# Will this change to a Trainium2 kernel pass its check?

The kernel runs 3 model parts in a row (vitl, musicgen, llama1b) on the 8 cores of one Trainium2 chip. It is written with Tile and Bass and kept as a source tree under src/, which a build step joins into one file. The check builds it, runs it in the instruction-level simulator with the race detector on, and compares the outputs with a reference. The source before the change passes.

## The change

~~~diff
--- a/src/schedule.py
+++ b/src/schedule.py
@@ -127,7 +127,7 @@
     mg_prepare.scale(k, m, "wk", "g_a", range(4))
     consts.fill(k, 3, 3, v.wo[:, 0:512])
     out[0].sums()
-    k.stream.some(4, "load_w2", behind=[first.recv[1]], depth=3)
+    k.stream.some(2, "load_w2", behind=[first.recv[1]], depth=3)
     consts.fill(k, 2, 3, v.wo[:, 0:512])
     out[0].scales()
     consts.fill(k, 2, 3, v.wo[:, 0:512])
@@ -167,7 +167,7 @@
     mg_prepare.scale(k, m, "cq", "g_c")
     merging.some(3, 0)
     own[0].sums()
-    k.stream.some(5, "load_w3", behind=[first.recv[1]], depth=3)
+    k.stream.some(2, "load_w3", behind=[first.recv[1]], depth=3)
     consts.fill(k, 2, 3)
     own[0].scales()
     consts.fill(k, 2, 3)
@@ -196,21 +196,21 @@
     cross[0].open()
     cross[0].sums()
     fold.products(k, "mg_fold_m", mg_prepare.products(m, "mlp"), 3)
-    k.stream.some(4, "load_w4", behind=[first.recv[1]], depth=3)
+    k.stream.some(2, "load_w4", behind=[first.recv[1]], depth=3)
     cross[0].scales()
     fold.biases(k, "mg_fold_m_out", mg_prepare.products(m, "mlp"), 3)
     cross[0].normalize()
     cross[0].leave()
     x.normed(first)
+    mg_prepare.scale(k, m, "up", "g_m", range(5))
     mg_attn.divide(k, m, 1)
     mg_attn.turn(k, m, 1)
     mg_attn.weigh(k, m, 1)
     mg_attn.project(k, m, 1)
     x.scatter_half(second)
-    mg_prepare.scale(k, m, "up", "g_m")
+    mg_prepare.scale(k, m, "up", "g_m", range(5, 8))
     cross[0].low()
     consts.preload(k, F.Gelu_apprx_tanh)
-    merging.some(3, 0)
     mg_mlp.up(k, m, 0)
     k.stream.some(9, "load_c5", behind=[first.hT])
     seen()
@@ -228,9 +228,9 @@
     result.sums()
     llama_rows.leave(k, l)
     x.gather(4, l.odd, l.xT)
+    merging.some(len(merging.units), 0)
     mg_cross.query(k, m, 1)
     mg_cross.peaks(k, m, 1)
-    merging.some(len(merging.units), 0)
     mg_cross.divide(k, m, 1)
     mg_cross.turn(k, m, 1)
     mg_cross.weigh(k, m, 1)
~~~

## Review

The change cuts three stream takes, splits one scale step, drops one merging step and moves another in src/schedule.py. What do lines 220 to 290 order around the merging steps, mg_cross and later streams?

~~~text
$ cat -n src/schedule.py | sed -n '220,290p'
220	    own[1].sums()
221	    own[1].scales()
222	    own[1].normalize()
223	    own[1].leave()
224	    x.normed(second)
225	    own[1].low()
226	    result.open()
227	    consts.preload(k, F.Exp)
228	    result.sums()
229	    llama_rows.leave(k, l)
230	    x.gather(4, l.odd, l.xT)
231	    mg_cross.query(k, m, 1)
232	    mg_cross.peaks(k, m, 1)
233	    merging.some(len(merging.units), 0)
234	    mg_cross.divide(k, m, 1)
235	    mg_cross.turn(k, m, 1)
236	    mg_cross.weigh(k, m, 1)
237	    llama_rows.gain(k, l)
238	    mg_cross.project(k, m, 1)
239	    x.scatter_half(second)
240	def llama1b(k, v, m, l, merging, outs):
241	    x, (first, second) = k.x, k.half
242	    cross, result = mg_own.cross(k, 1), mg_own.result(k, 1)
243	    llama_gate.gate(k, l, 0)
244	    k.stream.some(len(k.stream.parts), "load_last", behind=[l.xT], depth=4)
245	    store_half(k, outs[0], 0, first.rows)
246	    llama_rows.root(k, l)
247	    consts.preload(k, F.Silu)
248	    cross.open()
249	    llama_gate.gate(k, l, 1)
250	    llama_rows.scale(k, l)
251	    llama_gate.gate(k, l, 2)
252	    llama_gate.hidden(k, l, 0)
253	    cross.sums()
254	    llama_gate.gate(k, l, 3)
255	    llama_gate.hidden(k, l, 1)
256	    cross.scales()
257	    llama_gate.hidden(k, l, 2)
258	    llama_gate.hidden(k, l, 3)
259	    cross.normalize()
260	    cross.leave()
261	    x.normed(second)
262	    consts.preload(k, F.Gelu_apprx_tanh)
263	    cross.low()
264	    k.pool_after(l.hidT[3])
265	    x.gather_rows(6, first.top, first.rows1, 24)
266	    seen = x.gather_rows(7, v.y[1], second.rows, 24, hold=True)
267	    llama_down.down(k, l, (0, 1, 2))
268	    mg_mlp.up(k, m, 1)
269	    llama_down.down(k, l, (3,))
270	    for q in (0, 1):
271	        x.scatter(q, l.send[q], l.recv[q])
272	    store_half(k, outs[1], 0, first.rows1)
273	    mg_mlp.down(k, m, 1)
274	    seen()
275	    x.scatter_half(second)
276	    llama_down.own(k, l)
277	    x.gather_rows(4, l.y, l.all, 12)
278	    store_half(k, outs[0], 1, second.rows)
279	    result.open()
280	    for at in (0, 48):
281	        k.nc.sync.dma_start(out=outs[2][at : at + 48, :], in_=l.all[at : at + 48, :])
282	    result.sums()
283	    x.gather_rows(7, second.top, second.rows1, 24)
284	    store_half(k, outs[1], 1, second.rows1, [k.nc.sync, k.nc.scalar])
~~~

The schedule lines name stream and merging without their code. Which lines of src/ define or use the stream's some, the merging units and the class behind them?

~~~text
$ grep -rnE 'def some|def spread|merging|\.units|stream\b|class Stream|class Spread|load_w[0-9]|load_c[0-9]' src
src/vitl/plan.py:3:from src.common.stream import behind_own
src/musicgen/plan.py:2:from src.common.stream import behind_own
src/schedule.py:6:from src.common.stream import LARGE, Stream
src/schedule.py:33:    k.stream = Stream(k)
src/schedule.py:43:    merging = llama_merge.Merging(k, l)
src/schedule.py:45:    out = vitl(k, v, m, l, merging)
src/schedule.py:46:    musicgen(k, v, m, l, merging, out)
src/schedule.py:47:    llama1b(k, v, m, l, merging, outs)
src/schedule.py:56:    k.stream.plan([*mine, *theirs[:9]])
src/schedule.py:58:        k.stream.by_turns(both)
src/schedule.py:59:    k.stream.plan([*theirs[9:], *last[4:]])
src/schedule.py:60:    k.stream.some(3, "load_first")
src/schedule.py:73:    k.stream.some(12, "load_entry", behind=[second.hT])
src/schedule.py:75:def vitl(k, v, m, l, merging):
src/schedule.py:93:    k.stream.some(3, "load_w1", behind=[first.recv[1]], depth=3)
src/schedule.py:114:    k.stream.some(7, "load_c2", behind=[first.hT])
src/schedule.py:130:    k.stream.some(4, "load_w2", behind=[first.recv[1]], depth=3)
src/schedule.py:145:def musicgen(k, v, m, l, merging, out):
src/schedule.py:151:    k.stream.some(7, "load_c3", behind=[first.hT])
src/schedule.py:168:    merging.some(3, 0)
src/schedule.py:170:    k.stream.some(5, "load_w3", behind=[first.recv[1]], depth=3)
src/schedule.py:179:    merging.some(3, 0)
src/schedule.py:181:    merging.some(2, 0)
src/schedule.py:186:    k.stream.some(7, "load_c4", behind=[first.hT])
src/schedule.py:188:    merging.some(2, 1)
src/schedule.py:199:    k.stream.some(4, "load_w4", behind=[first.recv[1]], depth=3)
src/schedule.py:213:    merging.some(3, 0)
src/schedule.py:215:    k.stream.some(9, "load_c5", behind=[first.hT])
src/schedule.py:233:    merging.some(len(merging.units), 0)
src/schedule.py:240:def llama1b(k, v, m, l, merging, outs):
src/schedule.py:244:    k.stream.some(len(k.stream.parts), "load_last", behind=[l.xT], depth=4)
src/common/owner.py:72:def spread(k, name, w, rows, sel, out):
src/common/stream.py:4:class Stream:
src/common/stream.py:13:    def some(self, n, name, behind=(), depth=DEPTH):
src/common/vectors.py:16:    def spread(self, bank):
src/common/vectors.py:45:    def spread(self, bank):
src/llama1b/merge.py:25:        self.units = [(w, j, side) for w in (p.gate, p.up) for j in range(4) for side in (0, 1)]
src/llama1b/merge.py:26:    def some(self, n, half):
src/llama1b/merge.py:27:        now, self.units = self.units[:n], self.units[n:]
src/llama1b/plan.py:2:from src.common.stream import behind_own
~~~

The grep put the stream in src/common/stream.py and the merging units in src/llama1b/merge.py: some at line 27 cuts the first n units off the list. How does Stream.some queue loads, and what do behind and depth make them wait for?

~~~text
$ cat -n src/common/stream.py | sed -n '1,70p'
1	RING = 12
2	RUN = 1024
3	DEPTH = 8
4	class Stream:
5	    def __init__(self, core):
6	        self.core, self.next, self.parts = core, 0, []
7	        self.ring = [core.tc.alloc_semaphore(f"load{i}") for i in range(RING)]
8	    def plan(self, loads):
9	        self.parts += [(tensor, *part) for tensor, source in loads for part in in_runs(tensor, source)]
10	    def by_turns(self, loads):
11	        parts = [[(tensor, *part) for part in in_runs(tensor, source)] for tensor, source in loads]
12	        self.parts += [part for turn in zip(*parts) for part in turn]
13	    def some(self, n, name, behind=(), depth=DEPTH):
14	        nc, core = self.core.nc, self.core
15	        if behind:
16	            with core.section(f"{name}_behind") as s:
17	                nc.sync.keepalive_nop([nc.sync.lower_ap(t[:]) for t in behind])
18	                s.sp(nc.sync.nop())
19	                s.until(s.sp, *behind)
20	        now, self.parts = self.parts[:n], self.parts[n:]
21	        done, under_way, raised = {}, [], {}
22	        with core.tc.tile_critical(name=name, done=done):
23	            for tensor, dst, src in now:
24	                sem = self.ring[self.next % RING]
25	                self.next += 1
26	                if len(under_way) == depth:
27	                    nc.sync.wait_ge(*under_way.pop(0))
28	                nc.sync.dma_start(out=dst, in_=src).then_inc(sem, 16)
29	                raised[sem] = raised.get(sem, 0) + 16
30	                under_way.append((sem, raised[sem]))
31	                done[(sem, raised[sem])] = [t[:] for t in core.tensors_of(tensor)]
32	def behind_own(w):
33	    return w.rearrange("(q p e) c -> p q (e c)", q=4, e=2)
34	def in_runs(tensor, src):
35	    dst = tensor[:]
36	    if len(dst.shape) == 3 and dst.shape[1] == 2 * src.shape[1]:
37	        dst = dst.rearrange("p (q e) c -> p q (e c)", e=2)
38	    if len(dst.shape) == 2:
39	        return [(dst, src)]
40	    rows, cols = dst.shape[1:]
41	    step = max(1, 1024 // cols)
42	    part = lambda x, j, at: x[:, j : min(j + step, rows), at : min(at + RUN, cols)]
43	    return [(part(dst, j, at), part(src, j, at)) for j in range(0, rows, step) for at in range(0, cols, RUN)]
~~~

Stream.some takes the next n parts in plan order onto nc.sync, so smaller takes can push later parts to a later section. A reader that stands ahead of its part is hazard one. What is the plan order in lines 1 to 60?

~~~text
$ cat -n src/schedule.py | sed -n '1,60p'
1	from concourse import mybir
2	from src.common import consts, fold
3	from src.common.core import Core
4	from src.common.exchange import Exchange
5	from src.common.ops import F
6	from src.common.stream import LARGE, Stream
7	from src.common.vectors import Gains
8	from src.common.work import Half
9	from src.llama1b import down as llama_down
10	from src.llama1b import gate as llama_gate
11	from src.llama1b import merge as llama_merge
12	from src.llama1b import rows as llama_rows
13	from src.llama1b.plan import Plan as LlamaPlan
14	from src.musicgen import attn as mg_attn
15	from src.musicgen import cross as mg_cross
16	from src.musicgen import mlp as mg_mlp
17	from src.musicgen import own as mg_own
18	from src.musicgen import prepare as mg_prepare
19	from src.musicgen.plan import Plan as MgPlan
20	from src.vitl import attn as vitl_attn
21	from src.vitl import enter as vitl_enter
22	from src.vitl import mlp as vitl_mlp
23	from src.vitl import own as vitl_own
24	from src.vitl.plan import Plan as VitlPlan
25	E = mybir.EngineType
26	def store_half(k, out, h, rows, engines=()):
27	    engines = engines or [k.nc.sync]
28	    for q in range(4):
29	        at = out[192 * h : 192 * h + 192, 256 * q : 256 * q + 256]
30	        engines[q % len(engines)].dma_start(out=at.rearrange("(r i) f -> i r f", i=24), in_=rows[32 * q : 32 * q + 24])
31	def run(tc, ins, outs):
32	    k = Core(tc, ins, outs)
33	    k.stream = Stream(k)
34	    k.half = [Half(k, h) for h in (0, 1)]
35	    v, m, l = VitlPlan(k), MgPlan(k), LlamaPlan(k)
36	    k.first, k.gains = Gains(k, "first", [*v.first, *l.gains]), Gains(k, "gains", [*v.gains, *m.gains])
37	    k.filler = m.wo[:, 0:512]
38	    k.x = Exchange(k, [l.xT, l.all, *(t for w in k.half for t in (*w.recv, w.hT, w.rows, w.rows1))])
39	    with tc.manual_schedule(engines={E.Activation, E.DVE, E.Pool, E.SP}):
40	        stages(k, v, m, l, outs)
41	    k.x.close()
42	def stages(k, v, m, l, outs):
43	    merging = llama_merge.Merging(k, l)
44	    enter(k, v, m, l)
45	    out = vitl(k, v, m, l, merging)
46	    musicgen(k, v, m, l, merging, out)
47	    llama1b(k, v, m, l, merging, outs)
48	def enter(k, v, m, l):
49	    x, (first, second) = k.x, k.half
50	    vitl_enter.load(k, v)
51	    k.first.load(k.nc.scalar)
52	    v.cols.load(k.nc.scalar)
53	    vitl_enter.load_biases(k, v)
54	    consts.build(k)
55	    mine, theirs, last = v.loads(), m.loads(), l.loads()
56	    k.stream.plan([*mine, *theirs[:9]])
57	    for both in (last[0:2], last[2:4]):
58	        k.stream.by_turns(both)
59	    k.stream.plan([*theirs[9:], *last[4:]])
60	    k.stream.some(3, "load_first")
~~~

The plan is vitl loads, the first nine musicgen loads, llama loads 0 to 3 by turns, then the rest. Which tensors, shapes and memory does the vitl plan give, so that parts can be counted?

~~~text
$ cat -n src/vitl/plan.py | sed -n '1,80p'
1	from src.common.norm import Moments
2	from src.common.ops import BF16, F32
3	from src.common.stream import behind_own
4	from src.common.vectors import Columns
5	class Plan:
6	    def __init__(self, k):
7	        a, ins = k.arena, k.ins
8	        i = self.ins = {n.removeprefix("vitl_"): ins[n] for n in ins if n.startswith("vitl_")}
9	        self.wq, self.wk, self.wv = (a.place(f"vitl_{n}", f"vitl_{n}", [128, 8, 128], BF16) for n in ("wq", "wk", "wv"))
10	        self.wo = a.place("vitl_wo", "vitl_wo", [128, 1024], BF16)
11	        self.up = a.place("vitl_up", "vitl_up", [128, 8, 512], BF16)
12	        self.down = a.place("vitl_down", "vitl_down", [128, 4, 1024], BF16)
13	        entry = lambda name, shape, dtype=BF16: a.place("vitl_entry", name, shape, dtype)
14	        self.y = [a.place("vitl_y", f"vitl_y{h}", [128, 256], BF16) for h in (0, 1)]
15	        self.xown = [entry(f"xown{h}", [96, 256]) for h in (0, 1)]
16	        self.scaled = [entry(f"xscaled{h}", [128, 192], F32) for h in (0, 1)]
17	        self.b_o, self.b_down = (a.place("const", f"vitl_{n}", [4, 256], BF16) for n in ("b_o", "b_down"))
18	        self.gate = [a.place("flipT", f"vitl_gate{m}", [128, 192], F32, at=768 * m) for m in range(4)]
19	        self.moments = Moments(k, "const", "mx", 2)
20	        self.first = [("g_a", i["g_a"][:]), ("b_a", i["b_a"][:])]
21	        self.gains = [("vitl_g_m", i["g_m"][:]), ("vitl_b_m", i["b_m"][:])]
22	        self.cols = Columns(k, "vitl", [(n, i[b][:].unsqueeze(0)) for n, b in (("bq", "b_q"), ("bk", "b_k"), ("bv", "b_v"), ("bup", "b_up"))])
23	        self.bup = a.place("const", "vitl_up_bias", [128, 4], F32)
24	        self.bgate = a.place("const", "vitl_gate_bias", [128, 4], F32)
25	    def loads(self):
26	        i = self.ins
27	        t = lambda n: behind_own(i[n][:, :])
28	        return [(self.wk, t("w_k")), (self.wq, t("w_q")), (self.wv, t("w_v")), (self.wo, i["w_o"][:, :]), (self.up, t("w_up")),
29	                (self.down, i["w_down"][:, :].rearrange("(m p) e -> p m e", p=128))]
~~~

Which tensors, shapes and memory does src/musicgen/plan.py give, and in what order do its loads come?

~~~text
$ cat -n src/musicgen/plan.py | sed -n '1,80p'
1	from src.common.ops import BF16, F32
2	from src.common.stream import behind_own
3	class Plan:
4	    def __init__(self, k):
5	        a, ins = k.arena, k.ins
6	        self.ins = {n.removeprefix("musicgen_"): ins[n] for n in ins if n.startswith("musicgen_")}
7	        self.wq, self.wk, self.wv, self.cq = (a.place(f"mg_{n}", f"mg_{n}", [128, 8, 128], BF16) for n in ("wq", "wk", "wv", "cq"))
8	        self.ck, self.cv = (a.place(f"mg_{n}", f"mg_{n}", [128, 6, 128], BF16) for n in ("ck", "cv"))
9	        self.wo, self.co = (a.place(f"mg_{n}", f"mg_{n}", [128, 1024], BF16) for n in ("wo", "co"))
10	        self.up = a.place("mg_up", "mg_up", [128, 8, 512], BF16)
11	        self.down = a.place("mg_down", "mg_down", [128, 4, 1024], BF16)
12	        self.mem = a.place("vitl_entry", "mem", [128, 768], BF16)
13	        self.memT = a.place("vitl_entry", "memT", [128, 6, 128], BF16)
14	        self.kT = a.place("heads", "mem_kT", [128, 128], BF16)
15	        self.v = a.place("heads", "mem_v", [128, 128], BF16)
16	        self.bias = a.place("const", "mg_bias", [128, 3], F32)
17	        self.cbias = a.place("const", "mg_cbias", [128, 1], F32)
18	        self.ubias = a.place("const", "mg_ubias", [128, 4], F32)
19	        self.zero = a.place("const", "mg_zero", [128, 1], F32)
20	        self.gains = [(n, self.ins[n][:]) for n in ("g_a", "b_a", "g_c", "b_c", "g_m", "b_m")]
21	    def loads(self):
22	        i = self.ins
23	        t = lambda n: behind_own(i[n][:, :])
24	        source = lambda n: i[n][:, :].rearrange("(p j) e -> p j e", j=6)
25	        return [(self.mem, i["mem"][:, :]), (self.ck, source("w_ck")), (self.cv, source("w_cv")),
26	                (self.wq, t("w_q")), (self.wk, t("w_k")), (self.wv, t("w_v")), (self.wo, i["w_o"][:, :]), (self.cq, t("w_cq")), (self.co, i["w_co"][:, :]),
27	                (self.up, t("w_up")), (self.down, i["w_down"][:, :].rearrange("(m p) e -> p m e", p=128))]
~~~

Which tensors, shapes and memory does src/llama1b/plan.py give, and in what order do its loads come?

~~~text
$ cat -n src/llama1b/plan.py | sed -n '1,80p'
1	from src.common.ops import BF16, F32
2	from src.common.stream import behind_own
3	from src.llama1b.config import ROWS
4	class Plan:
5	    def __init__(self, k):
6	        a, ins = k.arena, k.ins
7	        self.ins = {n.removeprefix("llama1b_"): ins[n] for n in ins if n.startswith("llama1b_")}
8	        pieces = lambda n, shape: [a.place(f"llama_{n}", f"llama_{n}{i}", shape, BF16, at=8192 * i) for i in range(4)]
9	        self.gate, self.up = pieces("gate", [128, 4, 1024]), pieces("up", [128, 4, 1024])
10	        self.down = pieces("down", [128, 2, 2048])
11	        hid = lambda name, shape, dtype=BF16: a.place("llama_hid", f"l_{name}", shape, dtype)
12	        many = lambda n, name, *spec: [hid(f"{name}{i}", *spec) for i in range(n)]
13	        self.hidT = many(4, "hidT", [128, 2, ROWS])
14	        self.g, self.u, self.act = (many(2, name, [128, 2, ROWS], F32) for name in ("g", "u", "act"))
15	        self.y = hid("y", [128, 512])
16	        self.odd = hid("odd", [128, ROWS])
17	        self.square, self.root = hid("square", [128, 8, ROWS]), hid("root", [ROWS, 2], F32)
18	        self.parts, self.scale = hid("parts", [ROWS, 2, ROWS]), hid("scale", [128, ROWS], F32)
19	        self.xg = many(2, "xg", [128, 4, ROWS])
20	        self.diag = a.place("all", "l_diag", [128, 2, 8, 128], BF16, at=0)
21	        self.xT = a.place("hT", "l_xT", [128, 8, 8, 12], BF16, at=0)
22	        w = k.half[0]
23	        self.send, self.recv = w.send, w.recv
24	        self.all = a.place("all", "l_all", [ROWS, 2048], BF16)
25	        g = self.ins["g_m"]
26	        self.gains = [("g0", g[0:1024]), ("g1", g[1024:2048])]
27	    def wide(self, name):
28	        w = self.ins[name]
29	        for half in (0, 1):
30	            rows = behind_own(w[1024 * half : 1024 * half + 1024, :])
31	            for q in (0, 2):
32	                yield rows[:, q : q + 2, :]
33	    def loads(self):
34	        rows = self.ins["w_down"][:, :].rearrange("(m p) e -> p m e", p=128)
35	        gate, up = (list(zip(t, self.wide(n))) for t, n in ((self.gate, "w_gate"), (self.up, "w_up")))
36	        return [w[i] for t in (0, 1) for w in (gate, up) for i in (t, t + 2)] + [(t, rows[:, 2 * i : 2 * i + 2, :]) for i, t in enumerate(self.down)]
~~~

Per in_runs, vitl gives parts 0 to 11, musicgen 12 to 20, llama 21 to 36, mg_up 37 to 40, mg_down 41 to 44; the llama gate and up parts are counted with the width 2048 of the destination as in_runs rearranges it, [128, 2, 2048], two runs of 1024 in each of two rows. Which tensors do merging units read and write?

~~~text
$ cat -n src/llama1b/merge.py | sed -n '1,60p'
1	from src.common.ops import F, LEFT, RIGHT
2	def diagonals(k, p):
3	    with k.section("llama_diag") as s:
4	        for a in (0, 1):
5	            for j in range(8):
6	                s.act(k.nc.scalar.activation(out=p.diag[:, a, j, :], in_=k.consts.ident[:], func=F.Copy, scale=k.first[f"g{a}"][:, j : j + 1]))
7	        s.until(s.act, p.diag, k.consts.ident, k.first.wide)
8	def merge(k, p, units, banks):
9	    nc = k.nc
10	    with k.section("llama_merge") as s:
11	        for i, (w, j, side) in enumerate(units):
12	            cols, upper, lower = (LEFT, RIGHT)[side], w[j // 4], w[2 + j // 4]
13	            bank = banks[i % len(banks)]
14	            if i >= len(banks):
15	                nc.tensor.wait_ge(s.act.sem, i + 1 - len(banks))
16	            for a, rows in enumerate((upper, lower)):
17	                ins = nc.tensor.matmul(bank[:], lhsT=p.diag[:, a, j, :], rhs=rows[:, j % 4, cols], start=a == 0, stop=a == 1)
18	            nc.scalar.wait_ge(s.pe.sem, s.pe(ins))
19	            s.act(nc.scalar.activation(out=upper[:, j % 4, cols], in_=bank[:], func=F.Copy))
20	        s.until(s.pe, p.diag, *k.tensors_of(*(w[2 + j // 4] for w, j, _ in units)))
21	        s.until(s.act, *k.tensors_of(*(w[j // 4] for w, j, _ in units)), *banks[: len(units)])
22	class Merging:
23	    def __init__(self, k, p):
24	        self.k, self.p = k, p
25	        self.units = [(w, j, side) for w in (p.gate, p.up) for j in range(4) for side in (0, 1)]
26	    def some(self, n, half):
27	        now, self.units = self.units[:n], self.units[n:]
28	        merge(self.k, self.p, now, self.k.half_banks(half))
~~~

The units have j below 4, so w[0] and w[2] of gate and up serve; line 188 takes units 8 and 9 and reads row 0 of up0 and up2, parts 29 and 30, while part 36, the last of up2, now comes at line 186. Under the new takes load_last carries parts 54 to 76. Which llama tensors does gate read at line 243, ahead of load_last?

~~~text
$ cat -n src/llama1b/gate.py | sed -n '1,60p'
1	from src.common.ops import A, F, group
2	from src.llama1b.config import ROWS
3	from src.llama1b.rows import by_core
4	def gate(k, p, g):
5	    bank = k.banks[g]
6	    with k.section(f"llama_gate{g}") as s:
7	        for i, (w, m) in enumerate((w, m) for w in (p.gate, p.up) for m in (2 * g, 2 * g + 1)):
8	            cols = slice(128 * m, 128 * m + 128)
9	            merged = [(w[0][:, j, cols], p.xT[:, :, j, :]) for j in range(4)]
10	            apart = [(w[1 + 2 * a][:, j, cols], by_core(p.xg[a][:, j, :])) for a in (0, 1) for j in range(4)]
11	            group(k, s, by_core(bank[:, ROWS * i : ROWS * i + ROWS]), merged + apart)
12	        s.until(s.pe, p.xT, *p.xg, *(w[i] for w in (p.gate, p.up) for i in (0, 1, 3)), bank)
13	def hidden(k, p, g):
14	    nc, bank, act, dve = k.nc, k.banks[g], k.nc.scalar, k.nc.vector
15	    gate, up, mid = p.g[g % 2], p.u[g % 2], p.act[g % 2]
16	    r = p.scale[:].unsqueeze(1).broadcast_to([128, 2, ROWS])
17	    view = lambda i: bank[:, 2 * ROWS * i : 2 * ROWS * i + 2 * ROWS].rearrange("p (m t) -> p m t", m=2)
18	    with k.section(f"llama_hidden{g}") as s:
19	        act.wait_ge(s.dve.sem, s.dve(dve.tensor_tensor(out=gate[:], in0=view(0), in1=r, op=A.mult)))
20	        n = s.act(act.activation(out=mid[:], in_=gate[:], func=F.Silu))
21	        dve.wait_ge(s.dve.sem, s.dve(dve.tensor_tensor(out=up[:], in0=view(1), in1=r, op=A.mult)))
22	        dve.wait_ge(s.act.sem, n)
23	        s.dve(dve.tensor_tensor(out=p.hidT[g][:], in0=up[:], in1=mid[:], op=A.mult))
24	        s.until(s.dve, p.scale, gate, up, mid, p.hidT[g], bank)
~~~

Line 12 of gate.py names w[0], w[1] and w[3] of both matrices as read, so line 243 may read up1 and up3 before load_last writes them: hazard one has a concrete form. Where do the libraries handle a read of memory that was never written?

~~~text
$ grep -rnE '[uU]ninitiali[sz]ed|[uU]nwritten|never written|not written|read before|before (it|any) (is |was )?writ' lib/concourse
(library or docs, not printed)
~~~

Where do the docs describe tile_critical, done, and manual_schedule?

~~~text
$ grep -rnE 'tile_critical|manual_schedule|uninitiali|unwritten|never written|NaN|keepalive' docs
(library or docs, not printed)
~~~

lib/concourse/bass_interp_rust.pyi lines 453 and 462 show that unwritten or another tensor's bytes raise by default; docs/trainium-docs/programming-models/02-tile.md covers critical sections from line 118. What do its rules say on waits?

~~~text
$ cat -n docs/trainium-docs/programming-models/02-tile.md | sed -n '116,192p'
(library or docs, not printed)
~~~

By 02-tile.md line 153, in a section with done= Tile lets each access wait for what came earlier on that tensor; load_last comes after line 243, so this rule gives line 243 no wait for it. Hazard one stays open as a fault: does the changed kernel stop on the read of up1 and up3 at line 243?

## Verdict

1. Stream.some (stream.py 20) cuts n parts in plan order. By in_runs and the plans: vitl 0-11, musicgen 12-20, gate0/gate2 21-28, up0/up2 29-36, mg_up 37-40, mg_down 41-44, gate1 45-48, gate3 49-52, up1 53-56, up3 57-60, down 61-76.
2. Old takes before load_last, 3+12+3+7+4+7+5+7+4+9 = 61, end with up3. New takes, 3+12+3+7+2+7+2+7+2+9 = 54, stop after part 53, the first row of up1. Parts 54-60 move into load_last (line 244).
3. llama_gate.gate(0) at line 243 reads w[0], w[1], w[3] of gate and up (gate.py 10, 12). load_last comes after that call, so the rule on earlier work gives it no wait for load_last; its up1 and up3 writes likely wait for that read. up1 rows 1-3 and up3 are unwritten.
4. Other hazards: merging at 168-188 reads parts 21-30, loaded by line 151; mg_up is in by 186 before its fold at 198. Both scale calls cover tiles 0-7 after the fold and before mg_mlp.up.
5. The heaviest is step 3. By default the simulator raises on a read of unwritten bytes (bass_interp_rust.pyi 453, 462), so a bad read.

Forecast: bad read.

## The check

~~~text
tile_stack_vitl_musicgen_llama1b.py: 37 modules, 1470 lines
E   concourse.bass_interp.WorkerFailure: Worker process crashed during simulation: 1 (exit code 1), 3 (exit code 1), 4 (exit code 1), 5 (exit code 1), 6 (exit code 1), 7 (exit code 1), 8 (exit code 1)
E   Worker 1 raised RuntimeError: Attempt to read data for sbuf tensor timed_kernel/llama_up1_207 (id: 119) accessed memory that's uninitialized [len(self.mem_ids) = 170]
E   caused by RuntimeError: in instruction I-2613: OpDebugInfo(OpDebugInfoData { op_name: None, tensorizer_id: None, filename: Some("tile_stack_vitl_musicgen_llama1b.py"), lineno: Some(24), bass_funcname: Some("common_ops__group"), kernel_name: Some("test_tile_stack_vitl_musicgen_llama1b:timed_kernel"), 
E   (The other workers' errors are in this exception's `raised`, and on stderr.)
1 failed
~~~

## Finding the cause

The run stopped on llama_up1 read uninitialized from common_ops__group, the call at gate.py line 11. Does a take of 16 parts in load_c5, 45 to 60, bring up1 and up3 in ahead of line 243 and let the kernel pass?

Worker 1 (core 0) read llama_up1 uninitialized in group, which gate.py line 11 calls with w[1] and w[3] of p.up. The change cut load_w2 from 4 to 2, load_w3 from 5 to 2 and load_w4 from 4 to 2, 7 parts in all, and raised no later take. The takes before load_last thus sum to 54 instead of 61, and load_c5 ends with part 53, the first row of up1. Parts 54 to 56 (up1) and 57 to 60 (up3) went to load_last at line 244, behind gate(k, l, 0) at line 243. These loads come after the read in the written order, so the rule on earlier work gave the read no wait for them. The smaller takes stay; load_c5 takes the 7 parts.

~~~diff
--- a/src/schedule.py
+++ b/src/schedule.py
@@ -212,7 +212,7 @@
     cross[0].low()
     consts.preload(k, F.Gelu_apprx_tanh)
     mg_mlp.up(k, m, 0)
-    k.stream.some(9, "load_c5", behind=[first.hT])
+    k.stream.some(16, "load_c5", behind=[first.hT])
     seen()
     mg_mlp.down(k, m, 0)
     x.scatter_half(first)
~~~

The kernel likely passes: load_c5 now takes parts 45 to 60, so gate1, gate3, up1 and up3 are ordered before line 243, and load_last again holds the 16 parts of down. With depth 8 below the ring of 12, each semaphore's first load in load_c5 is awaited before its reuse.

~~~text
tile_stack_vitl_musicgen_llama1b.py: 37 modules, 1470 lines
Relative error of output 0 in the simulator: 3.860e-03
Relative error of output 1 in the simulator: 5.912e-03
Relative error of output 2 in the simulator: 6.884e-03
1 passed
~~~

## Why

In src/schedule.py the change cut load_w2, load_w3 and load_w4 by seven parts in all and raised no other count. Since Stream.some takes parts in plan order, the takes ahead of load_last fell from 61 parts to 54. Parts 54 to 60, the rest of llama_up1 and all of llama_up3, moved into load_last, behind llama_gate.gate(k, l, 0), which reads both. The run stopped on llama_up1 as uninitialized, in group. Raising load_c5 from 9 to 16 passed, with the smaller takes and the scale and merging edits kept. The runs do not show whether one cut alone would fail, and the message does not name llama_up3.

In these runs, the kernel passed where the takes written before the first llama_gate.gate call reached part 60, and failed where they stopped at part 53.

Read before the verdict: src/schedule.py:220-290, src/common/stream.py:1-70, src/schedule.py:1-60, src/vitl/plan.py:1-80, src/musicgen/plan.py:1-80, src/llama1b/plan.py:1-80, src/llama1b/merge.py:1-60, src/llama1b/gate.py:1-60, docs/trainium-docs/programming-models/02-tile.md:116-192.
